# Will this change to a Trainium2 kernel pass its check?

The kernel runs 3 model parts in a row (lintf, moonenc, read2) on the 8 cores of one Trainium2 chip. It is written with Tile and Bass and kept as a source tree under src/, which a build step joins into one file. The check builds it, runs it in the instruction-level simulator with the race detector on, and compares the outputs with a reference. The source before the change passes.

## The change

~~~diff
--- a/src/moonenc/attend.py
+++ b/src/moonenc/attend.py
@@ -3,25 +3,24 @@
 from src.moonenc import config as C
 def heads(K, l):
     pe, act, dve, M, T = K.pe, K.act, K.dve, K.m, K.mm
-    x = M.qkvA
+    x, pe0 = M.qkvA, l * C.PE_B
     pe.wait_ge(T.land_qkv[l], 16)
-    k0, k1, q = (banks.half(K.pairs, n)[:52] for n in (4, 5, 6))
-    for n, out in enumerate((k0, k1)):
-        mm.turn(pe, K.c.ident, [(out[:, i * P : (i + 1) * P], x[:, 3 * n + i, 52:104]) for i in range(3)]).then_inc(T.peB, 1)
-    mm.turn(pe, K.c.ident, [(q[:, i * P : (i + 1) * P], x[:, i, 0:52]) for i in range(6)]).then_inc(T.peB, 1)
-    dve.wait_ge(T.peB, l * C.PE_B + 1)
-    dve.tensor_copy(M.kT[:52, :384], k0[:, :384]).then_inc(T.dvB, 1)
-    act.wait_ge(T.peB, l * C.PE_B + 2)
+    k0, k1, q0, q1 = (banks.half(K.pairs, n)[:52] for n in (4, 5, 7, 6))
+    for out, tiles, cols in ((k0, range(3), slice(52, 104)), (k1, range(3, 6), slice(52, 104)), (q0, range(1), slice(0, 52)), (q1, range(1, 6), slice(0, 52))):
+        pairs = [(out[:, n * P : (n + 1) * P], x[:, i, cols]) for n, i in enumerate(tiles)]
+        mm.turn(pe, K.c.ident, pairs).then_inc(T.peB, 1)
+    act.wait_ge(T.peB, pe0 + 2)
     act.activation(M.kT[:52, 384:], k1[:, :384], AF.Copy).then_inc(T.acB, 1)
-    dve.wait_ge(T.peB, l * C.PE_B + 3)
-    dve.tensor_copy(M.qT[:52], q[:, :768]).then_inc(T.dvB, 1)
+    for n, (dst, src) in enumerate(((M.kT[:52, :384], k0[:, :384]), (M.qT[:52, :P], q0[:, :P]), (M.qT[:52, P:], q1[:, : 5 * P]))):
+        dve.wait_ge(T.peB, pe0 + (1, 3, 4)[n])
+        dve.tensor_copy(dst, src).then_inc(T.dvB, 1)
 def moved(l, i):
     on_act = sum(t <= i for t in C.ON_ACT)
     return l * len(C.ON_ACT) + on_act, l * (6 - len(C.ON_ACT)) + i + 1 - on_act
 def scores(K, l, i):
     pe, M, T = K.pe, K.m, K.mm
-    if i == 0:
-        pe.wait_ge(T.dvB, l * C.DV_B + 2)
+    if i < 2:
+        pe.wait_ge(T.dvB, l * C.DV_B + 2 + i)
         pe.wait_ge(T.acB, l * C.AC_B + 1)
     if i >= 2:
         pe.wait_ge(T.ex, 6 * l + i - 1)
@@ -71,10 +70,10 @@
     dve.wait_ge(T.ex, 6 * l + 6)
     dve.reciprocal(M.rs[:], M.rs[:]).then_inc(T.dvB, 1)
     dve.wait_ge(T.va, 6 * l + 6)
-    dve.wait_ge(T.dvB, l * C.DV_B + 3)
+    dve.wait_ge(T.dvB, l * C.DV_B + 4)
     out = banks.bank(K.pairs, 6)[:, :312].rearrange("p (i e) -> p i e", e=52)
     dve.tensor_tensor(M.mix[:], out, M.rs[:].unsqueeze(2).to_broadcast([P, 6, 52]), OP.mult).then_inc(T.dvB, 1)
-    pool.wait_ge(T.dvB, l * C.DV_B + 4)
+    pool.wait_ge(T.dvB, l * C.DV_B + 5)
     exchange.scatter(pool, M.mixA[:], M.mix[:], T.land_mix[l], getattr(T, f"out_mix{l}"), "R (S r) i e -> S (i r) R e", r=16)
 def run(K, l):
     def spin(count):
--- a/src/moonenc/config.py
+++ b/src/moonenc/config.py
@@ -7,6 +7,6 @@
 GAIN, VEC = 32, 32
 ROW = 64
 PE_A, AC_A, DV_A, PO_A = 5, 5, 12, 1
-PE_B, AC_B, DV_B = 3, 1, 4
+PE_B, AC_B, DV_B = 4, 1, 5
 PE_C, AC_C, DV_C, PO_C = 8, 5, 9, 1
 
--- a/src/moonenc/program.py
+++ b/src/moonenc/program.py
@@ -34,21 +34,23 @@
         project.turn_by_position(K, l)
         if l == 0:
             late.window(K, LC.LATE_WINDOWS[1])
+            spin(4, 5)
             late.send(K, 0)
             late.wait_all(K, K.pe, LC.LATE_WINDOWS[1].stop)
         else:
             fill.window(K, WINDOWS[2])
+            spin(4, 2)
             fill.wait_all(K, K.pe, WINDOWS[2].stop)
         attend.run(K, l)
         if l == 0:
             late.window(K, LC.LATE_WINDOWS[2])
-            mlp.merge(K, l, lambda: late.window(K, LC.LATE_WINDOWS[3]))
+            mlp.merge(K, l, lambda: (late.window(K, LC.LATE_WINDOWS[3]), spin(5, 3)))
             late.send(K, 1)
             late.wait_all(K, K.pe, 12)
         else:
             fill.window(K, WINDOWS[3])
             late.total(K, 1)
-            mlp.merge(K, l, lambda: (fill.window(K, WINDOWS[4]), K.pe.wait_ge(K.lm.y, 3)))
+            mlp.merge(K, l, lambda: (fill.window(K, WINDOWS[4]), spin(4, 2), K.pe.wait_ge(K.lm.y, 3)))
             fill.wait_all(K, K.pe, WINDOWS[4].stop)
         mlp.hidden(K, l)
         mlp.second(K, l)
--- a/src/read2/program.py
+++ b/src/read2/program.py
@@ -1,9 +1,11 @@
+from src.common import banks, warm
 from src.read2 import combine, fill, mlp, readout
 from src.read2.config import WINDOWS
 def enter(K):
     K.dve.wait_ge(K.mm.dvC, 18)
     mlp.enter(K)
     fill.window(K, WINDOWS[5])
+    warm.spin(K.pe, K.c.ident, banks.bank(K.pairs, 4), 5)
     mlp.hidden(K)
     mlp.partial(K)
     fill.window(K, WINDOWS[6])
~~~

## Review

The change splits the q transposes in src/moonenc/attend.py into two groups, moves counts in src/moonenc/config.py, and adds spin runs. This read is to show lines 1 to 80 of attend.py before the change: which banks, waits and counts stand around heads and scores?

~~~text
$ cat -n src/moonenc/attend.py | sed -n '1,80p'
1	from src.common import banks, exchange, mm, softmax, warm
2	from src.common.names import AF, OP, P
3	from src.moonenc import config as C
4	def heads(K, l):
5	    pe, act, dve, M, T = K.pe, K.act, K.dve, K.m, K.mm
6	    x = M.qkvA
7	    pe.wait_ge(T.land_qkv[l], 16)
8	    k0, k1, q = (banks.half(K.pairs, n)[:52] for n in (4, 5, 6))
9	    for n, out in enumerate((k0, k1)):
10	        mm.turn(pe, K.c.ident, [(out[:, i * P : (i + 1) * P], x[:, 3 * n + i, 52:104]) for i in range(3)]).then_inc(T.peB, 1)
11	    mm.turn(pe, K.c.ident, [(q[:, i * P : (i + 1) * P], x[:, i, 0:52]) for i in range(6)]).then_inc(T.peB, 1)
12	    dve.wait_ge(T.peB, l * C.PE_B + 1)
13	    dve.tensor_copy(M.kT[:52, :384], k0[:, :384]).then_inc(T.dvB, 1)
14	    act.wait_ge(T.peB, l * C.PE_B + 2)
15	    act.activation(M.kT[:52, 384:], k1[:, :384], AF.Copy).then_inc(T.acB, 1)
16	    dve.wait_ge(T.peB, l * C.PE_B + 3)
17	    dve.tensor_copy(M.qT[:52], q[:, :768]).then_inc(T.dvB, 1)
18	def moved(l, i):
19	    on_act = sum(t <= i for t in C.ON_ACT)
20	    return l * len(C.ON_ACT) + on_act, l * (6 - len(C.ON_ACT)) + i + 1 - on_act
21	def scores(K, l, i):
22	    pe, M, T = K.pe, K.m, K.mm
23	    if i == 0:
24	        pe.wait_ge(T.dvB, l * C.DV_B + 2)
25	        pe.wait_ge(T.acB, l * C.AC_B + 1)
26	    if i >= 2:
27	        pe.wait_ge(T.ex, 6 * l + i - 1)
28	    for n in range(2):
29	        out = K.pairs[i % 2][:, n, :384]
30	        last = pe.matmul(out, M.qT[:, i * P : (i + 1) * P], M.kT[:, n * 384 : (n + 1) * 384], start=True, stop=True)
31	    last.then_inc(T.sc, 1)
32	def row_max(K, l, i):
33	    K.dve.wait_ge(K.mm.sc, 6 * l + i + 1)
34	    softmax.minus_max(K.dve, K.m.nm[:, i : i + 1], K.pairs[i % 2][:, :, :384]).then_inc(K.mm.mx, 1)
35	def weights(K, l, i):
36	    act, M, T = K.act, K.m, K.mm
37	    act.wait_ge(T.mx, 6 * l + i + 1)
38	    if i >= 2:
39	        act.wait_ge(T.tn, 6 * l + i - 1)
40	    pr = M.pr[:, i % 2, :].rearrange("p (n k) -> p n k", n=2)
41	    softmax.exps(act, pr, K.pairs[i % 2][:, :, :384], M.nm[:, i : i + 1], M.rs[:, i : i + 1]).then_inc(T.ex, 1)
42	def turned(K, l, i):
43	    pe, T = K.pe, K.mm
44	    pe.wait_ge(T.ex, 6 * l + i + 1)
45	    if i >= 2:
46	        a, d = moved(l, i - 2)
47	        pe.wait_ge(T.eva, a)
48	        pe.wait_ge(T.evd, d)
49	    out = banks.half(K.pairs, 4 + i % 2)
50	    pr = K.m.pr[:, i % 2, :]
51	    mm.turn(pe, K.c.ident, [(out[:, t * P : (t + 1) * P], pr[:, t * P : (t + 1) * P]) for t in range(6)]).then_inc(T.tn, 1)
52	def out_of_psum(K, l, i):
53	    T, src, dst = K.mm, banks.half(K.pairs, 4 + i % 2)[:, :768], K.m.pT[:, i % 2].rearrange("p t q -> p (t q)")
54	    engine = K.act if i in C.ON_ACT else K.dve
55	    engine.wait_ge(T.tn, 6 * l + i + 1)
56	    if i >= 2:
57	        engine.wait_ge(T.va, 6 * l + i - 1)
58	    if i in C.ON_ACT:
59	        K.act.activation(dst, src, AF.Copy).then_inc(T.eva, 1)
60	    else:
61	        K.dve.tensor_copy(dst, src).then_inc(T.evd, 1)
62	def values(K, l, i):
63	    pe, M, T = K.pe, K.m, K.mm
64	    a, d = moved(l, i)
65	    pe.wait_ge(T.eva, a)
66	    pe.wait_ge(T.evd, d)
67	    out = banks.bank(K.pairs, 6)[:, i * 52 : (i + 1) * 52]
68	    mm.chain(pe, out, [(M.pT[:, i % 2, t, :], M.qkvA[:, t, 104:156]) for t in range(6)]).then_inc(T.va, 1)
69	def divided(K, l):
70	    dve, pool, M, T = K.dve, K.pool, K.m, K.mm
71	    dve.wait_ge(T.ex, 6 * l + 6)
72	    dve.reciprocal(M.rs[:], M.rs[:]).then_inc(T.dvB, 1)
73	    dve.wait_ge(T.va, 6 * l + 6)
74	    dve.wait_ge(T.dvB, l * C.DV_B + 3)
75	    out = banks.bank(K.pairs, 6)[:, :312].rearrange("p (i e) -> p i e", e=52)
76	    dve.tensor_tensor(M.mix[:], out, M.rs[:].unsqueeze(2).to_broadcast([P, 6, 52]), OP.mult).then_inc(T.dvB, 1)
77	    pool.wait_ge(T.dvB, l * C.DV_B + 4)
78	    exchange.scatter(pool, M.mixA[:], M.mix[:], T.land_mix[l], getattr(T, f"out_mix{l}"), "R (S r) i e -> S (i r) R e", r=16)
79	def run(K, l):
80	    def spin(count):
~~~

Those lines show heads writing k0, k1, q at half 4, 5, 6, and values using bank 6. The change puts q0 in half 7 and q1 in half 6. This read is to show the rest of run in src/moonenc/attend.py: where do values, spin and the first scores stand on the engine?

~~~text
$ cat -n src/moonenc/attend.py | sed -n '79,130p'
79	def run(K, l):
80	    def spin(count):
81	        warm.spin(K.pe, K.c.ident, banks.bank(K.pairs, 7), count)
82	    heads(K, l)
83	    spin(1)
84	    for i in range(2):
85	        scores(K, l, i)
86	        row_max(K, l, i)
87	    spin(3)
88	    for i in range(C.TILES):
89	        weights(K, l, i)
90	        if i and i - 1 in C.ON_ACT:
91	            out_of_psum(K, l, i - 1)
92	        if i + 2 < C.TILES:
93	            scores(K, l, i + 2)
94	            row_max(K, l, i + 2)
95	        turned(K, l, i)
96	        if i not in C.ON_ACT:
97	            out_of_psum(K, l, i)
98	        if i:
99	            values(K, l, i - 1)
100	    values(K, l, C.TILES - 1)
101	    divided(K, l)
102	    K.act.preload_act_table(AF.Gelu_apprx_tanh)
~~~

attend.py line 83 spins in bank 7, right after heads. The earlier lines left open what half and bank mean in memory. This search is to show the body of src/common/banks.py: how do half 7 and bank 7 overlap?

~~~text
$ grep -rnE . src/common/banks.py
1:from src.common.names import BF, F32, P
2:def place(nc):
3:    return [nc.alloc_psum_tensor(f"pair{k}", [P, 2, 512], F32) for k in range(4)]
4:def bank(pairs, k):
5:    return pairs[k // 2][:, k % 2, :]
6:def half(pairs, k):
7:    return pairs[k // 2][:, k % 2, :].bitcast(BF)
~~~

Half 7 is the same bank as bank 7. This search is to show the whole of src/common/warm.py: what instruction does a spin issue, over which columns and partitions, and does it wait for or increment anything?

~~~text
$ grep -rnE . src/common/warm.py
1:from src.common.names import P
2:def spin(pe, ident, bank, count):
3:    out = bank.rearrange("p (n c) -> p n c", c=P)
4:    rhs = ident[:].unsqueeze(1).to_broadcast([P, 4, P])
5:    for _ in range(count):
6:        pe.matmul(out, ident[:], rhs, start=True, stop=True)
~~~

A spin writes all 512 columns of its bank with start=True, with no wait and no increment. So the spin of line 83 can overwrite q0 before the vector engine copies it. This read is to show src/moonenc/program.py: what stands around the new spins in banks 4 and 5?

~~~text
$ cat -n src/moonenc/program.py | sed -n '1,65p'
1	from src.common import banks, warm
2	from src.lintf import config as LC
3	from src.lintf import late
4	from src.moonenc import attend, mlp, normed, project
5	from src.moonenc import config as C
6	from src.read2 import fill
7	from src.read2.config import WINDOWS
8	def prepare(K):
9	    K.pool.memset(K.m.hM[96:, 3, :], 1.0).then_inc(K.mm.vec, 1)
10	    for n, t in enumerate((K.m.qT, K.m.kT)):
11	        K.pool.wait_ge(K.mm.vec, 3 + n)
12	        K.pool.memset(t[:], 0.0).then_inc(K.mm.vec, 1)
13	def run(K):
14	    M, T = K.m, K.mm
15	    def spin(bank, count):
16	        warm.spin(K.pe, K.c.ident, banks.bank(K.pairs, bank), count)
17	    for n, sends in (("ready", 1), ("mix", 1), ("h", 4), ("p", 4)):
18	        K.pool.wait_ge(getattr(K.lm, "out_" + n), 16 * sends)
19	    K.pool.sem_inc(T.vec, 1)
20	    for e in (K.pe, K.act, K.dve):
21	        e.wait_ge(T.vec, 6)
22	    fill.wait_all(K, K.pe, WINDOWS[0].stop)
23	    for l in range(2):
24	        K.dve.wait_ge(K.lm.y if l == 0 else T.dvC, 1 if l == 0 else C.DV_C)
25	        normed.rows(K, M.x0 if l == 0 else M.x[:], T.dvA, T.poA, l * C.PO_A, l * C.DV_A)
26	        if l == 0:
27	            late.window(K, LC.LATE_WINDOWS[0])
28	        else:
29	            fill.window(K, WINDOWS[1])
30	            spin(4, 3)
31	        normed.turned(K, M.hT, C.GAIN + 2 * l, 0, T.peA, T.acA, T.dvA, l * C.PE_A, l * C.AC_A, l * C.DV_A)
32	        spin(4, 2)
33	        project.sums(K, l)
34	        project.turn_by_position(K, l)
35	        if l == 0:
36	            late.window(K, LC.LATE_WINDOWS[1])
37	            late.send(K, 0)
38	            late.wait_all(K, K.pe, LC.LATE_WINDOWS[1].stop)
39	        else:
40	            fill.window(K, WINDOWS[2])
41	            fill.wait_all(K, K.pe, WINDOWS[2].stop)
42	        attend.run(K, l)
43	        if l == 0:
44	            late.window(K, LC.LATE_WINDOWS[2])
45	            mlp.merge(K, l, lambda: late.window(K, LC.LATE_WINDOWS[3]))
46	            late.send(K, 1)
47	            late.wait_all(K, K.pe, 12)
48	        else:
49	            fill.window(K, WINDOWS[3])
50	            late.total(K, 1)
51	            mlp.merge(K, l, lambda: (fill.window(K, WINDOWS[4]), K.pe.wait_ge(K.lm.y, 3)))
52	            fill.wait_all(K, K.pe, WINDOWS[4].stop)
53	        mlp.hidden(K, l)
54	        mlp.second(K, l)
~~~

A second hazard is the spin in bank 4. This read is to show src/read2/fill.py: does a fill window put a wait on PE?

~~~text
$ cat -n src/read2/fill.py | sed -n '1,50p'
1	from src.common import banks, gaps, mm
2	from src.common.names import AF, P
3	from src.common.stream import RING
4	from src.read2 import config as C
5	from src.order import N
6	def wait_all(K, engine, units):
7	    gaps.wait_all(engine, K.rm.fd, K.rm.fa, C.FILL, units)
8	def turns(K, units):
9	    pe, R = K.pe, K.r
10	    for u in units:
11	        g, b = (u // 4, u % 4) if u < 24 else (u - 24, 4)
12	        gaps.wait_bank(pe, K.rm.fd, K.rm.fa, C.FILL, u)
13	        load = N[f"r.tab{g}"]
14	        pe.wait_ge(K.ring[load % RING], 16 * (load // RING + 1))
15	        out = banks.half(K.pairs, C.FILL[u][0])
16	        if b < 4:
17	            pairs = [(out[:, t * P : (t + 1) * P], R.tab[:, g * C.TILES + t, b * P : (b + 1) * P]) for t in range(C.TILES)]
18	        else:
19	            pairs = [(out[64 * (t // 4) : 64 * (t // 4) + 64, (t % 4) * P : (t % 4 + 1) * P], R.tab[:, g * C.TILES + t, 512:]) for t in range(C.TILES)]
20	        mm.turn(pe, K.c.ident, pairs).then_inc(K.rm.fp, 1)
21	def out(K, units, engine):
22	    R = K.r
23	    for u in units:
24	        if C.FILL[u][1] != engine:
25	            continue
26	        g, b = (u // 4, u % 4) if u < 24 else (u - 24, 4)
27	        src = banks.half(K.pairs, C.FILL[u][0])
28	        dst, src = (R.tabT[:, C.SLOT[g], b, :], src) if b < 4 else (R.tab4[:, g, :], src[:, :512])
29	        if engine == "dve":
30	            K.dve.wait_ge(K.rm.fp, u + 1)
31	            K.dve.tensor_copy(dst, src).then_inc(K.rm.fd, 1)
32	        else:
33	            K.act.wait_ge(K.rm.fp, u + 1)
34	            K.act.activation(dst, src, AF.Copy).then_inc(K.rm.fa, 1)
35	def window(K, units):
36	    turns(K, units)
37	    out(K, units, "act")
38	    out(K, units, "dve")
~~~

The windows put gaps.wait_bank on PE before a unit, and copies follow on the vector or scalar engine. This search is to show all of src/common/gaps.py: for which earlier unit does wait_bank make PE wait, and on which counts?

~~~text
$ grep -rnE . src/common/gaps.py
1:def moved(table, u):
2:    engine = table[u][1]
3:    return engine, sum(e == engine for _, e in table[: u + 1])
4:def wait_out(engine, dve_mark, act_mark, table, u):
5:    by, count = moved(table, u)
6:    engine.wait_ge(dve_mark if by == "dve" else act_mark, count)
7:def wait_all(engine, dve_mark, act_mark, table, units):
8:    for by, mark in (("dve", dve_mark), ("act", act_mark)):
9:        engine.wait_ge(mark, sum(e == by for _, e in table[:units]))
10:def wait_bank(engine, dve_mark, act_mark, table, u):
11:    before = [w for w in range(u) if table[w][0] == table[u][0]]
12:    if before:
13:        wait_out(engine, dve_mark, act_mark, table, before[-1])
~~~

wait_bank makes PE wait for an earlier unit in the same bank. This read is to show src/read2/config.py: which units stand in the windows of layer 1, and what lies in banks 4 and 5?

~~~text
$ cat -n src/read2/config.py | sed -n '1,30p'
1	D, WIDE, EXTRA, HID, OWN, EPS = 576, 416, 160, 192, 16, 1e-6
2	KB, KP = 6, 96
3	GROUPS, TILES = 6, 8
4	HALF = 288
5	SLOT = (1, 2, 3, 0, 4, 5)
6	_WINDOWS = (
7	    ((5, "act"), (6, "dve"), (5, "act")),
8	    ((5, "act"), (7, "act")), ((5, "act"), (7, "dve"), (6, "dve"), (5, "act"), (7, "dve"), (6, "act")), ((4, "act"),),
9	    ((5, "act"), (7, "act"), (6, "act")),
10	    ((5, "act"), (7, "act"), (6, "act"), (5, "dve"), (7, "dve"), (6, "dve")), ((6, "act"), (7, "dve"), (6, "act"), (7, "dve")),
11	    ((6, "act"), (7, "dve"), (6, "act"), (7, "dve"), (6, "act")),
12	)
13	FILL = sum(_WINDOWS, ())
14	_ENDS = [sum(map(len, _WINDOWS[: n + 1])) for n in range(len(_WINDOWS))]
15	WINDOWS = [range(end - len(w), end) for w, end in zip(_WINDOWS, _ENDS)]
~~~

The read2 tables put unit 11 alone in bank 4, copied by act; the bank waits of units 12 to 14 are for units in banks 5, 7 and 6, so the layer-1 merge spin in bank 4 looks unguarded. This read is to show lines 1 to 65 of src/moonenc/mlp.py: where does the callback of mlp.merge run, which engine reads bank 4, and does any wait stand before it?

~~~text
$ cat -n src/moonenc/mlp.py | sed -n '1,65p'
1	from src.common import banks, mm, warm
2	from src.common.names import AF, OP, P
3	from src.common.stream import RING
4	from src.moonenc import config as C
5	from src.moonenc import normed
6	from src.order import N
7	def wait_load(K, name):
8	    n = N["m." + name]
9	    K.pe.wait_ge(K.ring[n % RING], 16 * (n // RING + 1))
10	def merge(K, l, meanwhile):
11	    pe, dve, M, T = K.pe, K.dve, K.m, K.mm
12	    pe0, dv0 = l * C.PE_C, l * C.DV_C
13	    pe.wait_ge(T.land_mix[l], 16)
14	    x = M.mixA[:].rearrange("p s e -> p (s e)").rearrange("p (c b) -> p b c", b=4)
15	    out = banks.half(K.pairs, 0)
16	    mm.turn(pe, K.c.ident, [(out[: C.KP, b * C.OWN : (b + 1) * C.OWN], x[:, b, :]) for b in range(4)]).then_inc(T.peC, 1)
17	    dve.wait_ge(T.peC, pe0 + 1)
18	    dve.tensor_copy(M.mT[:].rearrange("p b t -> p (b t)"), out[: C.KP, : 4 * C.OWN]).then_inc(T.dvC, 1)
19	    wait_load(K, f"wo{l}")
20	    warm.spin(pe, K.c.ident, banks.bank(K.pairs, 6), 1)
21	    pe.wait_ge(T.dvC, dv0 + 1)
22	    acc = banks.bank(K.pairs, 1)[: C.OWN, : C.D]
23	    mm.chain(pe, acc, [(M.mT[:, b, :], M.w["o"][:, b, :]) for b in range(C.KB)]).then_inc(T.peC, 1)
24	    dve.wait_ge(T.peC, pe0 + 2)
25	    dve.tensor_tensor(M.x[:], acc, M.x0 if l == 0 else M.x[:], OP.add).then_inc(T.dvC, 1)
26	    dve.wait_ge(T.dvC, dv0 + 2)
27	    meanwhile()
28	    normed.rows(K, M.x[:], T.dvC, T.poC, l * C.PO_C, dv0 + 2)
29	    normed.turned(K, M.hM, C.GAIN + 2 * l + 1, 1, T.peC, T.acC, T.dvC, pe0 + 2, l * C.AC_C, dv0 + 2)
30	def hidden(K, l):
31	    pe, act, M, T = K.pe, K.act, K.m, K.mm
32	    wait_load(K, f"up{l}")
33	    wait_load(K, f"b_up{l}")
34	    warm.spin(pe, K.c.ident, banks.bank(K.pairs, 6), 1)
35	    pe.wait_ge(T.dvC, l * C.DV_C + 8)
36	    pe.wait_ge(T.acC, l * C.AC_C + 2)
37	    m = 0
38	    for g, count in enumerate(C.UP):
39	        acc = banks.bank(K.pairs, 4 + g)
40	        for n in range(count):
41	            pairs = []
42	            for b in range(C.KB):
43	                k = C.KP + (b == C.KB - 1)
44	                pairs.append((M.up[:k, b, :].rearrange("p (c m) -> p m c", m=C.HB)[:, m + n, :], M.hM[:k, b, :]))
45	            last = mm.chain(pe, acc[:, n * C.OWN : (n + 1) * C.OWN], pairs)
46	        last.then_inc(T.peC, 1)
47	        act.wait_ge(T.peC, l * C.PE_C + 5 + g)
48	        dst = M.hid[:, m : m + count, :].rearrange("p m t -> p (m t)")
49	        act.activation(dst, acc[:, : count * C.OWN], AF.Gelu_apprx_tanh).then_inc(T.acC, 1)
50	        m += count
51	    act.preload_act_table(AF.Exp)
52	def second(K, l):
53	    pe, dve, M, T = K.pe, K.dve, K.m, K.mm
54	    acc = banks.bank(K.pairs, 0)[: C.OWN, : C.D]
55	    row = slice(C.ROW, C.ROW + 1)
56	    wait_load(K, "b_dn")
57	    mm.chain(pe, acc, [(K.c.ones[row, : C.OWN], K.c.rows[row, l * C.D : (l + 1) * C.D])], stop=False)
58	    wait_load(K, f"dn{l}")
59	    m = 0
60	    for g, count in enumerate(C.UP):
61	        pe.wait_ge(T.acC, l * C.AC_C + 3 + g)
62	        last = mm.chain(pe, acc, [(M.hid[:, m + n, :], M.dn[:, m + n, :]) for n in range(count)], start=False, stop=g == 2)
63	        m += count
64	    last.then_inc(T.peC, 1)
65	    dve.wait_ge(T.peC, l * C.PE_C + 8)
~~~

mlp.py line 21 waits for a vector copy, and FILL unit 11 is copied by the scalar engine. This search is to show every use of peB, dvB, acB, PE_B, DV_B and AC_B: can another engine or stale total meet the moved counts?

~~~text
$ grep -rnE 'peB|dvB|acB|PE_B|DV_B|AC_B|"B"|ABC' src
src/moonenc/config.py:10:PE_B, AC_B, DV_B = 3, 1, 4
src/moonenc/plan.py:35:NAMES = ("peA", "acA", "dvA", "poA", "peB", "acB", "dvB", "sc", "mx", "ex", "tn", "evd", "eva", "va", "peC", "acC", "dvC", "poC", "vec")
src/moonenc/attend.py:10:        mm.turn(pe, K.c.ident, [(out[:, i * P : (i + 1) * P], x[:, 3 * n + i, 52:104]) for i in range(3)]).then_inc(T.peB, 1)
src/moonenc/attend.py:11:    mm.turn(pe, K.c.ident, [(q[:, i * P : (i + 1) * P], x[:, i, 0:52]) for i in range(6)]).then_inc(T.peB, 1)
src/moonenc/attend.py:12:    dve.wait_ge(T.peB, l * C.PE_B + 1)
src/moonenc/attend.py:13:    dve.tensor_copy(M.kT[:52, :384], k0[:, :384]).then_inc(T.dvB, 1)
src/moonenc/attend.py:14:    act.wait_ge(T.peB, l * C.PE_B + 2)
src/moonenc/attend.py:15:    act.activation(M.kT[:52, 384:], k1[:, :384], AF.Copy).then_inc(T.acB, 1)
src/moonenc/attend.py:16:    dve.wait_ge(T.peB, l * C.PE_B + 3)
src/moonenc/attend.py:17:    dve.tensor_copy(M.qT[:52], q[:, :768]).then_inc(T.dvB, 1)
src/moonenc/attend.py:24:        pe.wait_ge(T.dvB, l * C.DV_B + 2)
src/moonenc/attend.py:25:        pe.wait_ge(T.acB, l * C.AC_B + 1)
src/moonenc/attend.py:72:    dve.reciprocal(M.rs[:], M.rs[:]).then_inc(T.dvB, 1)
src/moonenc/attend.py:74:    dve.wait_ge(T.dvB, l * C.DV_B + 3)
src/moonenc/attend.py:76:    dve.tensor_tensor(M.mix[:], out, M.rs[:].unsqueeze(2).to_broadcast([P, 6, 52]), OP.mult).then_inc(T.dvB, 1)
src/moonenc/attend.py:77:    pool.wait_ge(T.dvB, l * C.DV_B + 4)
~~~

The complete list has dvB incremented by the vector engine and peB by PE, with waits in attend.py, and no other file counting on them. Two overwrites stand open, in bank 7 and in layer 1 in bank 4. What does the check report for the changed kernel?

## Verdict

1. The change splits q into q0 (half 7) and q1 (half 6), raises PE_B to 4 and DV_B to 5, and adds spins in banks 4 and 5.
2. Counts: the vector engine copies kT, q0, q1 in order, so dvB+2 and dvB+3 cover scores 0 and 1; reciprocal gives +4, mix +5. The grep shows no other user. Closed.
3. Bank 7 likely fires: banks.py lines 4 to 7 make half 7 the same bank as bank 7. attend.py line 83 spins there after heads, and warm.py line 6 writes all 512 columns without a wait. Formerly q lay in half 6. Now the vector copy of q0 waits for peB, but PE waits for dvB first in scores, after the spin.
4. Bank 4 in layer 1: FILL unit 11 is copied by the scalar engine; units 12 to 14 wait for units 8 to 10, and mlp.py line 21 waits for a vector copy. No PE wait that was read covers it, so it is likely a second race.
5. The read2 spin in bank 4 follows mlp.second's acC waits. FILL unit 11 is waited for in program.py line 52. Closed.
6. Step 3 weighs most: unordered write and read.

Forecast: data race.

## The check

~~~text
tile_stack_lintf_moonenc_read2.py: 41 modules, 1648 lines
E   concourse.bass_interp.WorkerRaceCondition: Worker process crashed during simulation: 1 (exit code 1), 2 (exit code 1), 3 (exit code 1), 5 (exit code 1), 6 (exit code 1), 7 (exit code 1), 8 (exit code 1)
E   Worker 1 raised bass_rust.PsumBankConflict: PSUM bank conflict (core 0): PE WRITE(pair3) and the earlier DVE READ(pair3) both use PSUM bank 7, partitions 0-31, and nothing orders them: the earlier instruction is DVE instruction #85 and engine PE is only synchronized with DVE instructions through #83. Two engines may not access one 2048-byte PSUM bank within the same 32-partition quadrant at the same time, reads included and whether or not their bytes overlap (here partitions 0-51 on DVE and 0-127 on PE): the bank is one single-ported RAM per partition and the hardware does not arbitrate. On trn2 the NEFF runs to completion and NRT reports TRAINIUM_NC_ERROR_TYPE_PSUM_COLLISION (NRT_EXEC_COMPLETED_WITH_ERR, code 1004), a colliding read can return corrupted data and a colliding Activation or DVE write is mostly dropped; measured for every pairing of a PE write, an Activation read or write and a DVE read or write in one block, clean across quadrants and across banks. Order the two with a semaphore wait, or put them on different banks. (neuron-cc's scheduler fences such pairs, in a pa
E   Prior Instruction I-1321 : DVE TensorCopy wait:S[m_peB]>=3 out=[dt.bfloat16@timed_kernel/m_qT_151_set:[[768, 52], [1, 128]]] in=[dt.bfloat16@pair3_set+1024:[[2048, 52], [1, 128]]]  update:S[m_dvB]++1 layer=timed_kernel
E   Current Instruction I-1324 :  PE Matmult out=[dt.float32@pair3_set+512:[[1024, 128], [1, 512]]] in=[dt.bfloat16@timed_kernel/c_ident_94_set:[[128, 128], [0, 4], [1, 128]], dt.bfloat16@timed_kernel/c_ident_94_set:[[128, 128], [1, 128]]] start_tensor_calc=True stop_tensor_calc=True tile_size=(128, 128) tile_position=(0, 0)  layer=timed_kernel
E   Prior READ AP: PhysicalAccessPattern(ap=[[2048, 52], [1, 128]], offset=1024, dtype=dt.bfloat16, dynamic_ap_info=None, memref='pair3', memsetref='pair3_set', shape_register=None, bass_ap=None)
E   Current WRITE AP: PhysicalAccessPattern(ap=[[1024, 128], [1, 512]], offset=512, dtype=dt.float32, dynamic_ap_info=None, memref='pair3', memsetref='pair3_set', shape_register=None, bass_ap=None)
E   Prior Instruction Traceback:
E     File "test_sim_stack_lintf_moonenc_read2.py", line 1161, in test_tile_stack_lintf_moonenc_read2
E       _rtest()
E     File "test_sim_stack_lintf_moonenc_read2.py", line 867, in test_tile_stack_lintf_moonenc_read2
E       _ret = tile_stack_lintf_moonenc_read2_kernel(tc, ins, outs)
E     File "src/main.py:12, in tile_stack_lintf_moonenc_read2_kernel
E       schedule__run(tc, ins, outs)
E     File "src/schedule.py:62, in schedule__run
E       moonenc_program__run(K)
E     File "src/moonenc/program.py:44, in moonenc_program__run
E       moonenc_attend__run(K, l)
E     File "src/moonenc/attend.py:81, in moonenc_attend__run
E       moonenc_attend__heads(K, l)
E     File "src/moonenc/attend.py:16, in moonenc_attend__heads
E       dve.tensor_copy(dst, src).then_inc(T.dvB, 1)
E   Current Instruction Traceback:
E     File "test_sim_stack_lintf_moonenc_read2.py", line 1161, in test_tile_stack_lintf_moonenc_read2
E       _rtest()
E     File "test_sim_stack_lintf_moonenc_read2.py", line 867, in test_tile_stack_lintf_moonenc_read2
E       _ret = tile_stack_lintf_moonenc_read2_kernel(tc, ins, outs)
E     File "src/main.py:12, in tile_stack_lintf_moonenc_read2_kernel
E       schedule__run(tc, ins, outs)
E     File "src/schedule.py:62, in schedule__run
E       moonenc_program__run(K)
E     File "src/moonenc/program.py:44, in moonenc_program__run
E       moonenc_attend__run(K, l)
E     File "src/moonenc/attend.py:82, in moonenc_attend__run
E       spin(1)
E     File "src/moonenc/attend.py:80, in spin
E       common_warm__spin(K.pe, K.c.ident, common_banks__bank(K.pairs, 7), count)
E     File "src/common/warm.py:6, in common_warm__spin
E       pe.matmul(out, ident[:], rhs, start=True, stop=True)
E   (The other workers' errors are in this exception's `raised`, and on stderr.)
1 failed
~~~

## Finding the cause

The message confirms bank 7: the PE matmult of warm.spin writes while the vector copy of q0 is unordered, engine PE knowing vector instructions through #83. One way out is a bank whose readers PE has already waited for. This read is to show src/moonenc/normed.py: which engines read banks 0 to 3 in turned, and on which counts?

~~~text
$ cat -n src/moonenc/normed.py | sed -n '1,45p'
1	from src.common import banks, mm, norm
2	from src.common.names import AF, OP
3	from src.moonenc import config as C
4	def rows(K, x, dv, po, po0, dv0, meanwhile=None):
5	    dve, pool, M = K.dve, K.pool, K.m
6	    var = M.mv[:, 1:2]
7	    norm.moments(dve, M.st, x, C.D).then_inc(dv, 1)
8	    dve.wait_ge(dv, dv0 + 1)
9	    dve.bn_aggr(M.mv[:], M.st[:]).then_inc(dv, 1)
10	    dve.wait_ge(dv, dv0 + 2)
11	    dve.tensor_scalar(var, var, C.EPS, None, OP.add).then_inc(dv, 1)
12	    pool.wait_ge(dv, dv0 + 3)
13	    norm.inverse(pool, M.rstd[:], var, K.c.half[: C.OWN]).then_inc(po, 1)
14	    if meanwhile:
15	        meanwhile()
16	    dve.wait_ge(po, po0 + 1)
17	    norm.center(dve, M.xh[:], x, M.mv[:, 0:1], M.rstd[:]).then_inc(dv, 1)
18	def turned(K, out, gain, pair, pe, ac, dv, pe0, ac0, dv0):
19	    x = K.m.xh[:].rearrange("p (c b) -> p b c", b=4)
20	    K.pe.wait_ge(dv, dv0 + 4)
21	    for n in range(2):
22	        bank = banks.half(K.pairs, 2 * pair + n)
23	        pairs = [(bank[: C.KP, b * C.OWN : (b + 1) * C.OWN], x[:, 2 * n + b, :]) for b in range(2)]
24	        mm.turn(K.pe, K.c.ident, pairs).then_inc(pe, 1)
25	    for n, engine, mark in ((0, K.dve, dv), (1, K.act, ac)):
26	        bank = banks.half(K.pairs, 2 * pair + n)
27	        engine.wait_ge(pe, pe0 + n + 1)
28	        for b in range(2):
29	            src, dst = bank[: C.KP, b * C.OWN : (b + 1) * C.OWN], out[: C.KP, 2 * n + b, :]
30	            at = gain + 4 * (2 * n + b)
31	            g = K.c.cols[: C.KP, at : at + 1]
32	            if n == 0:
33	                K.dve.tensor_scalar(dst, src, g, None, OP.mult).then_inc(mark, 1)
34	            else:
35	                K.act.activation(dst, src, AF.Copy, scale=g).then_inc(mark, 1)
~~~

Bank 0 is read by the vector engine at line 33 under dv0+5 and dv0+6, and project.sums waits for dvA+6 on PE, so those reads precede heads; the scalar engine reads the second bank of the pair. This search is to show src/common/stream.py: could a load PE awaits in mlp.merge order PE after FILL unit 11?

~~~text
$ grep -rnE . src/common/stream.py
1:RING = 16
2:def ring(tc):
3:    return [tc.alloc_semaphore(f"load{k}") for k in range(RING)]
4:def run(queue, K, names, numbers, loads):
5:    for name in names:
6:        if not isinstance(name, str):
7:            marks, semaphore, count = name
8:            queue.wait_ge(getattr(getattr(K, marks), semaphore), count)
9:            continue
10:        n = numbers[name]
11:        if n >= RING:
12:            queue.wait_ge(K.ring[n % RING], 16 * (n // RING))
13:        queue.dma_start(*loads[name]).then_inc(K.ring[n % RING], 16)
~~~

A load queue may wait on named marks, and each load's count guards ring reuse, so line 19 of mlp.py could carry an order. This search is to show the whole of src/order.py: which mark tuples stand before m.wo1 and do any name fa, the count of the scalar fill copies?

~~~text
$ grep -rnE . src/order.py
1:EARLY = ("l.g_a", "l.b_a", "l.g_m", "l.b_m")
2:FIRST = (
3:    "l.x0", "l.x1", "l.x2", "l.x3", "l.x4", "l.x5", "l.b_q", "l.b_k", "l.wq", "l.wk", "l.wv", "l.b_v",
4:    "l.b_o", "l.wo0", "l.wo1", "l.b_mup", "l.wu", "l.wd", "l.b_mdown",
5:    "m.g_a0", "m.g_m0", "m.g_a1", "m.g_m1", "m.b_dn",
6:)
7:OWN = ("l.xo", "m.cos", "m.sin")
8:REST = (
9:    ("lm", "land_mix", 16), ("lm", "out_mix", 16), "m.up0", "m.b_up0",
10:    ("lm", "land_h3", 16), ("lm", "out_h", 64), "m.wq0", "m.wk0", "m.wv0", "m.wo0", "r.tab0",
11:    ("lm", "land_p3", 16), ("lm", "out_p", 64), "m.dn0",
12:    ("mm", "land_qkv0", 16), ("mm", "out_qkv0", 16), "r.tab1", "m.wq1", "m.wk1", "m.wv1",
13:    ("mm", "land_mix0", 16), ("mm", "out_mix0", 16), "r.tab2", ("mm", "peC", 2), "m.wo1", ("mm", "peC", 7), "m.up1", "m.b_up1",
14:    ("mm", "peC", 8), "m.dn1", ("mm", "land_qkv1", 16), ("mm", "out_qkv1", 16), "r.tab3", "r.tab4",
15:    ("mm", "land_mix1", 16), ("mm", "out_mix1", 16), "r.tab5", "r.gate", "r.up", "r.wd", "r.g_m", "r.g_out",
16:)
17:N = {name: n for n, name in enumerate(EARLY + FIRST + OWN + tuple(x for x in REST if isinstance(x, str)))}
~~~

The order tuples before m.wo1 name no fa, and the marks of lm and mm they name are all reached by layer 0's merge, before FILL unit 11 is issued in layer 1, so the load of m.wo1 gives PE no order after FILL unit 11: the bank-4 spin of layer 1 stays unguarded. Bank 0 has its reads covered before heads and before the merge callback. Does the kernel pass with q0 and that spin in bank 0?

PsumBankConflict in bank 7: PE instruction I-1324, the spin(1) in attend.run, writes the whole bank, while the vector copy I-1321 (wait peB>=3) reads q0 from pair3. The change's tuple (4, 5, 7, 6) put q0 into the bank that spin uses; PE waits for dvB in scores, after that spin. With q0 in half 0, scores 0 is the next PE write there, behind dvB+2, the count of that copy; earlier vector reads of bank 0 are behind dvA+6 in project.sums. The same kind of fault likely follows in layer 1: the change's spin(4, 2) in the merge callback has no wait for the scalar copy of FILL unit 11 from bank 4. Bank 0 is free there, as mlp.py line 21 waits for its copy.

~~~diff
--- a/src/moonenc/attend.py
+++ b/src/moonenc/attend.py
@@ -5,7 +5,7 @@
     pe, act, dve, M, T = K.pe, K.act, K.dve, K.m, K.mm
     x, pe0 = M.qkvA, l * C.PE_B
     pe.wait_ge(T.land_qkv[l], 16)
-    k0, k1, q0, q1 = (banks.half(K.pairs, n)[:52] for n in (4, 5, 7, 6))
+    k0, k1, q0, q1 = (banks.half(K.pairs, n)[:52] for n in (4, 5, 0, 6))
     for out, tiles, cols in ((k0, range(3), slice(52, 104)), (k1, range(3, 6), slice(52, 104)), (q0, range(1), slice(0, 52)), (q1, range(1, 6), slice(0, 52))):
         pairs = [(out[:, n * P : (n + 1) * P], x[:, i, cols]) for n, i in enumerate(tiles)]
         mm.turn(pe, K.c.ident, pairs).then_inc(T.peB, 1)
--- a/src/moonenc/program.py
+++ b/src/moonenc/program.py
@@ -50,7 +50,7 @@
         else:
             fill.window(K, WINDOWS[3])
             late.total(K, 1)
-            mlp.merge(K, l, lambda: (fill.window(K, WINDOWS[4]), spin(4, 2), K.pe.wait_ge(K.lm.y, 3)))
+            mlp.merge(K, l, lambda: (fill.window(K, WINDOWS[4]), spin(0, 2), K.pe.wait_ge(K.lm.y, 3)))
             fill.wait_all(K, K.pe, WINDOWS[4].stop)
         mlp.hidden(K, l)
         mlp.second(K, l)
~~~

The kernel likely passes: q0 in bank 0 is copied before scores 0 writes that bank, the spin of attend.run has bank 7 to itself again, and the layer-1 merge spin no longer meets the scalar copy in bank 4. The other new spins likely raise nothing.

~~~text
tile_stack_lintf_moonenc_read2.py: 41 modules, 1648 lines
Relative error of output 0 in the simulator: 3.094e-03
Relative error of output 1 in the simulator: 3.559e-03
Relative error of output 2 in the simulator: 8.994e-03
1 passed
~~~

The fix was run again with one part left out at a time (lines of the changed kernel):
- src/moonenc/attend.py:8: needed; without it: E   concourse.bass_interp.WorkerRaceCondition: Worker process crashed during simulation: 2 (exit code 1), 3 (exit code 1), 4 (exit code 1), 5 (exit code 1), 6 (exit code 1), 8 (exit code 1)
- src/moonenc/program.py:53: needed; without it: E   concourse.bass_interp.WorkerRaceCondition: Worker process crashed during simulation: 1 (exit code 1), 2 (exit code 1), 3 (exit code 1), 4 (exit code 1), 5 (exit code 1), 6 (exit code 1), 7 (exit c

## Why

The change put q0 into half 7 in src/moonenc/attend.py, the PSUM bank that spin(1) in attend.run overwrites; PE waited for the dvB count of q0's copy later, in scores. The first run reported PsumBankConflict in bank 7 between the spin's matmult and the DVE copy. In src/moonenc/program.py the layer-1 merge spin(4, 2) likely met the scalar copy of FILL unit 11 in bank 4. With q0 and that spin in bank 0 the kernel passed; leaving out either move gave WorkerRaceCondition, but those lines name no bank, so unit 11 rests on the source. In these runs the spin of attend.run failed with q0 in the spin's bank, and held, before the change and after the fix, with the q tiles in banks that PE next wrote after its dvB waits in scores.

Read before the verdict: src/moonenc/attend.py:1-80, src/moonenc/attend.py:79-130, src/moonenc/program.py:1-65, src/read2/fill.py:1-50, src/read2/config.py:1-30, src/moonenc/mlp.py:1-65.
